# Will this change to a Trainium2 kernel pass its check?

The kernel runs 3 model parts in a row (switch, bloom560, glmedge) on the 8 cores of one Trainium2 chip. It is written with Tile and Bass and kept as a source tree under src/, which a build step joins into one file. The check builds it, runs it in the instruction-level simulator with the race detector on, and compares the outputs with a reference. The source before the change passes.

## The change

~~~diff
--- a/src/bloom560/attention.py
+++ b/src/bloom560/attention.py
@@ -1,8 +1,8 @@
 from src.bloom560.qkv import K, Q, TURNED, V, Projection
-from src.common.softmax import Units
+from src.common.softmax import Units, spread
 class Attention(Units):
-    order = [(h, 2 * c + i) for c in range(3) for h in range(2) for i in range(2)] + [(1, 7), (0, 7), (1, 6), (0, 6)]
-    units = [(h, i, 128 * i + 128) for h, i in order]
+    order = [(0, range(0, 4)), (1, range(0, 4)), (0, range(4, 8)), (1, range(7, 3, -1))]
+    units = [(h, i, 128 * i + 128) for h, tiles in order for i in tiles]
     on_dve = (1, 3, 5, 7, 9, 11, 13)
     def __init__(self, k, projections):
         super().__init__(k)
@@ -14,21 +14,19 @@
             for counter, tick in self.projections[c].ticks[m]:
                 counter.wait(self.k.nc.tensor, tick)
     def score(self, u):
-        if u % 4 == 0:
-            self.wait_for(u // 4, Q, K)
-        if u in (8, 9):
-            self.wait_for(u - 6, TURNED)
+        if u % 8 == 0:
+            self.wait_for(u // 8, Q, K)
+        if u == 9:
+            self.wait_for(1, TURNED)
         super().score(u)
     def turn(self, u, *only):
         if u == 1:
             self.wait_for(0, V)
         super().turn(u, *only)
     def mix(self, u):
-        if u % 4 == 0:
-            self.wait_for(u // 4, TURNED)
+        if u % 8 == 0:
+            self.wait_for(u // 8, TURNED)
         super().mix(u)
-    def place(self, u):
-        return 2 * self.units[u][0] + self.units[u][1] % 2
     def q(self, head, tile):
         return (self.k.a.qb2 if head else self.k.a.qa2)[:, 128 * tile : 128 * tile + 128]
     def bias(self, head, tile, n):
@@ -36,36 +34,25 @@
     def weights(self, p, j):
         return p[:, 128 * j : 128 * j + 128]
     def sent(self, g, i, n, turned, on_act):
-        pairs = []
-        for h in range(2):
-            lo, hi = max(i, 2 * h), min(i + n, 2 * h + 2)
-            if lo < hi:
-                out = self.k.a.mix2[64 * h : 64 * h + 64, 4 * (lo % 2) : 4 * (lo % 2 + hi - lo), 32 * g : 32 * g + 32]
-                pairs.append((out, turned[:, 128 * (lo - i) : 128 * (hi - i)].rearrange("p (s j) -> p s j", j=32)))
-        return pairs
+        return spread(self.k.a.mix2[64 * (g % 2) : 64 * (g % 2) + 64, :, 64 * (g // 2) : 64 * (g // 2) + 64], i, n, turned)
 def attention(k, biases):
     k.dve.wait(k.nc.scalar, biases)
     k.dve.wait(k.nc.vector, biases)
-    last = {}
-    zero, one, two, three = (Projection(k, c, banks, last) for c, banks in enumerate(((3, 1, 5, 7), (3, 1, 1, 3), (3, 1, 1, 1), (3, 3, 3, 3))))
-    for m in (K, Q):
-        zero.project(m)
-        zero.take(m)
-    zero.project(V)
-    Attention(k, (zero, one, two, three)).run({
-        (0, "score"): lambda: (zero.take(V), one.project(K)),
-        (1, "score"): lambda: (one.take(K), one.project(Q)),
-        (1, "mix"): zero.turn,
-        (2, "score"): lambda: (one.take(Q), one.project(V)),
-        (3, "score"): lambda: one.take(V),
-        (3, "turn"): one.turn,
-        (4, "score"): lambda: two.project(K),
-        (5, "score"): lambda: (two.take(K), two.project(Q)),
-        (6, "score"): lambda: (two.take(Q), two.project(V)),
-        (6, "mix"): lambda: (two.take(V), three.project(K)),
-        (7, "score"): lambda: (three.take(K), three.project(Q)),
-        (7, "turn"): two.turn,
-        (8, "score"): lambda: (three.take(Q), three.project(V)),
-        (8, "mix"): lambda: (three.take(V), three.turn()),
+    one, two = Projection(k, 0, (1, 0, 5, 7)), Projection(k, 1, (1, 3, 3, 3))
+    first, second = range(3), range(3, 6)
+    one.project(K)
+    one.take(K)
+    one.project(Q)
+    one.take(Q)
+    one.project(V, first)
+    Attention(k, (one, two)).run({
+        (1, "score"): lambda: (one.project(V, second), one.take(V)),
+        (2, "score"): lambda: two.project(K, first), (2, "turn"): one.turn,
+        (3, "score"): lambda: (two.project(K, second), two.take(K)),
+        (3, "mix"): lambda: two.project(Q, first, one.ticks[Q]),
+        (4, "turn"): lambda: two.project(Q, second), (5, "score"): lambda: two.take(Q),
+        (5, "turn"): lambda: two.project(V, first, two.ticks[K]),
+        (6, "turn"): lambda: two.project(V, second), (7, "score"): lambda: two.take(V),
+        (8, "score"): two.turn,
     })
 
--- a/src/bloom560/front.py
+++ b/src/bloom560/front.py
@@ -27,5 +27,5 @@
             last = nc.tensor.transpose(zt[:, 128 * t : 128 * t + 128], a.z2[:, 3 * i + t :: KIN], a.ident[:])
         k.pe.wait(eng, k.pe(last))
         out = a.z2t[:, :, 3 * i : 3 * i + 3, :].rearrange("p c k j -> p k c j")
-        counter(copy(out, zt.rearrange("p (k c j) -> p k c j", k=3, c=4)))
+        counter(copy(out, zt.rearrange("p (k c j) -> p k c j", k=3, c=2)))
 
--- a/src/bloom560/plan.py
+++ b/src/bloom560/plan.py
@@ -9,10 +9,10 @@
     **stack(W0 + 57_344, ("alibi2", [2, 1024], F32), end=WU2),
     **stack(
         A0,
-        ("y0b", [768], BF), ("z2", [768], BF), ("z2t", [4, 6, 32], BF), ("qa2", [1024], BF), ("qb2", [1024], BF), ("k2", [1024], BF),
+        ("y0b", [768], BF), ("z2", [768], BF), ("z2t", [2, 6, 64], BF), ("qa2", [1024], BF), ("qb2", [1024], BF), ("k2", [1024], BF),
         ("vt2", [1024], BF), ("v2", [8, 2, 65], BF), ("nat2", [4, 64], BF), end=A0 + 22_016,
     ),
-    **stack(A0 + 22_016, *((f"zall2_{c}", [8, 6, 32], BF) for c in range(4)), ("mix2", [8, 128], BF), ("got2", [8, 128], BF)),
+    **stack(A0 + 22_016, ("zall2_0", [8, 6, 64], BF), ("zall2_1", [8, 6, 64], BF), ("mix2", [8, 128], BF), ("got2", [8, 128], BF)),
     **stack(A0 + 22_016, ("hid2", [32, 128], BF), ("h3t", [8, 128], BF), ("z3", [1024], BF)),
     **stack(A0 + 38_944, ("y1b", [1024], BF), ("brow2", [2, 1024], BF), end=A0 + 45_088),
     **stack(
--- a/src/bloom560/qkv.py
+++ b/src/bloom560/qkv.py
@@ -2,44 +2,42 @@
 from src.common.arena import BF
 from src.common.kernel import ACTF, ALU
 Q, K, V, TURNED = range(4)
-N = 256
 class Projection:
-    def __init__(self, k, c, banks, last):
-        self.k, self.c, self.banks, self.ticks, self.last = k, c, banks, {}, last
-        self.cols, self.z = slice(N * c, N * c + N), getattr(k.a, f"zall2_{c}")[:].rearrange("p r k j -> p k r j")
-    def bank(self, m):
-        for counter, tick in self.last.get(self.banks[m], ()):
-            counter.wait(self.k.nc.tensor, tick)
-        return self.k.a.bank(self.banks[m])
-    def project(self, m):
+    def __init__(self, k, c, banks):
+        self.k, self.c, self.banks, self.ticks, self.projected = k, c, banks, {}, {}
+        self.z = (k.a.zall2_1 if c else k.a.zall2_0)[:]
+    def project(self, m, steps=range(KIN), free=()):
         a, nc = self.k.a, self.k.nc
-        out = self.bank(m)[:, 0:N].rearrange("p (r j) -> p r j", r=8)
-        for t in range(KIN):
-            last = nc.tensor.matmul(out, a.wqkv2[:, t, m, :], self.z[:, t, :, :], start=t == 0, stop=t == KIN - 1)
-        self.projected = self.k.pe(last)
+        for counter, tick in free:
+            counter.wait(nc.tensor, tick)
+        bank, z = a.bank(self.banks[m]), self.z.rearrange("p r k (b j) -> p k b r j", b=2)
+        for t in steps:
+            last = nc.tensor.matmul(bank.rearrange("p (b r j) -> p b r j", b=2, r=8), a.wqkv2[:, t, m, :], z[:, t, :, :, :], start=t == 0, stop=t == KIN - 1)
+        if steps[-1] == KIN - 1:
+            self.projected[m] = self.k.pe(last)
     def take(self, m):
-        k, a, v, s = self.k, self.k.a, self.k.nc.vector, self.k.nc.scalar
-        bank, head_a, head_b = a.bank(self.banks[m])[:, 0:N], slice(0, 64), slice(64, 128)
-        k.pe.wait(s if m == V else v, self.projected)
+        k, a, c, v, s = self.k, self.k.a, self.c, self.k.nc.vector, self.k.nc.scalar
+        cols, bank, head_a, head_b = slice(512 * c, 512 * c + 512), a.bank(self.banks[m]), slice(0, 64), slice(64, 128)
         if m == V:
-            ticks = [(k.act, k.act(s.activation(a.vt2[:, self.cols], bank, ACTF.Identity, bias=a.bias2[:, 2:3])))]
-        elif m == K:
-            ticks = [(k.dve, k.dve(v.tensor_scalar(a.k2[:, self.cols], bank, a.bias2[:, 1:2], None, op0=ALU.add)))]
-        else:
-            k.pe.wait(s, self.projected)
-            one = k.act(s.activation(a.qa2[head_a, self.cols], bank[head_a, :], ACTF.Identity, bias=a.bias2[head_a, 3:4], scale=0.125))
-            two = k.dve(v.tensor_scalar(a.qb2[head_b, self.cols], bank[head_b, :], a.bias2[head_b, 0:1], 0.125, op0=ALU.add, op1=ALU.mult))
-            ticks = [(k.act, one), (k.dve, two)]
-        self.ticks[m] = self.last[self.banks[m]] = ticks
+            k.pe.wait(s, self.projected[V])
+            self.ticks[V] = [(k.act, k.act(s.activation(a.vt2[:, cols], bank, ACTF.Identity, bias=a.bias2[:, 2:3])))]
+            return
+        k.pe.wait(v, self.projected[m])
+        if m == K:
+            self.ticks[K] = [(k.dve, k.dve(v.tensor_scalar(a.k2[:, cols], bank, a.bias2[:, 1:2], None, op0=ALU.add)))]
+            return
+        k.pe.wait(s, self.projected[Q])
+        one = k.act(s.activation(a.qa2[head_a, cols], bank[head_a, :], ACTF.Identity, bias=a.bias2[head_a, 3:4], scale=0.125))
+        two = k.dve(v.tensor_scalar(a.qb2[head_b, cols], bank[head_b, :], a.bias2[head_b, 0:1], 0.125, op0=ALU.add, op1=ALU.mult))
+        self.ticks[Q] = [(k.act, one), (k.dve, two)]
     def turn(self):
         k, a, c, nc = self.k, self.k.a, self.c, self.k.nc
         for counter, tick in self.ticks[V]:
             counter.wait(nc.tensor, tick)
-        self.bank(TURNED)
-        vt = a.bank(self.banks[TURNED], dtype=BF)[:, 0:N]
-        for i in range(2):
-            last = nc.tensor.transpose(vt[:, 128 * i : 128 * i + 128], a.vt2[:, N * c + 128 * i : N * c + 128 * i + 128], a.ident[:])
+        vt = a.bank(self.banks[TURNED], dtype=BF)[:, 0:512]
+        for i in range(4):
+            last = nc.tensor.transpose(vt[:, 128 * i : 128 * i + 128], a.vt2[:, 512 * c + 128 * i : 512 * c + 128 * i + 128], a.ident[:])
         k.pe.wait(nc.scalar, k.pe(last))
-        out = a.v2[:, 2 * c : 2 * c + 2, :, 0:64]
-        self.ticks[TURNED] = self.last[self.banks[TURNED]] = [(k.act, k.act(nc.scalar.copy(out, vt.rearrange("p (i h e) -> p i h e", i=2, h=2))))]
+        out = a.v2[:, 4 * c : 4 * c + 4, :, 0:64]
+        self.ticks[TURNED] = [(k.act, k.act(nc.scalar.copy(out, vt.rearrange("p (i h e) -> p i h e", i=4, h=2))))]
 
--- a/src/bloom560/sections.py
+++ b/src/bloom560/sections.py
@@ -22,7 +22,7 @@
 def attend(k):
     with section(
         k, "bloom_attention",
-        pe="ps ident vrows wraw2 ba2 wext2 bx2 wqkv2 zall2_0 zall2_1 zall2_2 zall2_3 vt2 qa2 qb2 k2 p2 pt2 v2 nat2 zeros",
+        pe="ps ident vrows wraw2 ba2 wext2 bx2 wqkv2 zall2_0 zall2_1 vt2 qa2 qb2 k2 p2 pt2 v2 nat2 zeros",
         act="ps zeros bias2 qa2 vt2 v2 s2 negm2 p2 pt2 mix2",
         dve="ps cols bias2 qa2 qb2 k2 v2 alibi2 negm2 s2 pt2 rec2 nat2 mix2",
         pool="strip3",
--- a/src/schedule.py
+++ b/src/schedule.py
@@ -17,8 +17,8 @@
         exchange(k, [(a.back_in[:], a.back[:])], rearrange=ROWS, sizes=dict(j=16))
         fallback(k, flag)
         bloom.begin(k)
-        quarters = enumerate((a.zall2_0, a.zall2_1, a.zall2_2, a.zall2_3))
-        exchange(k, [(out[:].rearrange("p r k j -> p r (k j)"), a.z2t[:, c, :, :].rearrange("p k j -> p (k j)")) for c, out in quarters], repeat="R p f -> S p R f")
+        halves = enumerate((a.zall2_0, a.zall2_1))
+        exchange(k, [(out[:].rearrange("p r k t -> p r (k t)"), a.z2t[:, c, :, :].rearrange("p k t -> p (k t)")) for c, out in halves], repeat="R p f -> S p R f")
         bloom.attend(k)
         y0.own()
         exchange(k, [(a.got2[:], a.mix2[:])], rearrange=HEADS)
~~~

## Review

The diff makes attention.py import spread from src.common.softmax and drops the place override of class Attention. Where are spread, place and Units defined, and which other files use them?

~~~text
$ grep -rnE 'spread|def place|\.place\(|Units|mix2|got2|zall2|z2t' src
src/bloom560/sections.py:15:        act="ps zeros y0b mv2 z2t",
src/bloom560/sections.py:18:        touch(k, pe="comb", act="z2t", dve="y0b z2")
src/bloom560/sections.py:21:        finished(k, k.dve, "z2t")
src/bloom560/sections.py:25:        pe="ps ident vrows wraw2 ba2 wext2 bx2 wqkv2 zall2_0 zall2_1 zall2_2 zall2_3 vt2 qa2 qb2 k2 p2 pt2 v2 nat2 zeros",
src/bloom560/sections.py:26:        act="ps zeros bias2 qa2 vt2 v2 s2 negm2 p2 pt2 mix2",
src/bloom560/sections.py:27:        dve="ps cols bias2 qa2 qb2 k2 v2 alibi2 negm2 s2 pt2 rec2 nat2 mix2",
src/bloom560/sections.py:31:        touch(k, pe="wqkv2", act="qa2 vt2 v2 p2", dve="k2 qb2 s2 mix2")
src/bloom560/sections.py:34:        rest(k, "z2t")
src/bloom560/sections.py:45:        pe="ps zeros ones brow2 ident y0b got2 wo2 z3 h3t hid2 y1b " + " ".join(f"wd2_{i}" for i in range(8)),
src/bloom560/sections.py:51:        rest(k, "mix2")
src/bloom560/front.py:29:        out = a.z2t[:, :, 3 * i : 3 * i + 3, :].rearrange("p c k j -> p k c j")
src/bloom560/plan.py:12:        ("y0b", [768], BF), ("z2", [768], BF), ("z2t", [4, 6, 32], BF), ("qa2", [1024], BF), ("qb2", [1024], BF), ("k2", [1024], BF),
src/bloom560/plan.py:15:    **stack(A0 + 22_016, *((f"zall2_{c}", [8, 6, 32], BF) for c in range(4)), ("mix2", [8, 128], BF), ("got2", [8, 128], BF)),
src/bloom560/outproj.py:19:            last = nc.tensor.matmul(a.ps[:, lo:hi], a.got2[:, r, :], a.wo2[:, r, lo:hi], start=False, stop=r == 7, skip_group_check=True)
src/bloom560/attention.py:2:from src.common.softmax import Units
src/bloom560/attention.py:3:class Attention(Units):
src/bloom560/attention.py:30:    def place(self, u):
src/bloom560/attention.py:43:                out = self.k.a.mix2[64 * h : 64 * h + 64, 4 * (lo % 2) : 4 * (lo % 2 + hi - lo), 32 * g : 32 * g + 32]
src/bloom560/qkv.py:9:        self.cols, self.z = slice(N * c, N * c + N), getattr(k.a, f"zall2_{c}")[:].rearrange("p r k j -> p k r j")
src/switch/attention.py:2:from src.common.softmax import Units, spread
src/switch/attention.py:4:class Attention(Units):
src/switch/attention.py:45:            return spread(k.a.mix1[0:64, :, 64 * g : 64 * g + 64], i, n, turned)
src/switch/attention.py:47:        return spread(Shifted(k.a.mix1[64:128, :, :], half * 64), i, n, turned)
src/schedule.py:20:        quarters = enumerate((a.zall2_0, a.zall2_1, a.zall2_2, a.zall2_3))
src/schedule.py:21:        exchange(k, [(out[:].rearrange("p r k j -> p r (k j)"), a.z2t[:, c, :, :].rearrange("p k j -> p (k j)")) for c, out in quarters], repeat="R p f -> S p R f")
src/schedule.py:24:        exchange(k, [(a.got2[:], a.mix2[:])], rearrange=HEADS)
src/common/softmax.py:5:def spread(half, i, n, turned):
src/common/softmax.py:14:class Units:
src/common/softmax.py:22:    def place(self, u):
src/common/softmax.py:25:        return (6 + u // 4 % 2 if u < self.last else 7 - u // 4 % 2), self.place(u)
src/common/softmax.py:85:    def places(self, first, n):
src/build.py:181:    def place(name):
~~~

Class Units and spread are both in src/common/softmax.py: spread at line 5, place at line 22, and line 25 picks banks 6 and 7 for output. How does Units use place, order its hooks score, turn and mix, and choose banks and slots?

~~~text
$ cat -n src/common/softmax.py | sed -n '1,80p'
1	from src.common.arena import BF
2	from src.common.kernel import ACTF, ALU
3	from src.common.warm import warm
4	COLUMNS = (slice(0, 65), slice(65, 130))
5	def spread(half, i, n, turned):
6	    if n == 4:
7	        return [(half.rearrange("p s (b j) -> p b s j", b=2), turned.rearrange("p (b s j) -> p b s j", b=2, s=8))]
8	    pairs, at = [], 0
9	    while n:
10	        m, b, s = 2 - i % 2 if n > 1 else 1, i // 2, 4 * (i % 2)
11	        pairs.append((half[:, s : s + 4 * m, 32 * b : 32 * b + 32], turned[:, at : at + 128 * m].rearrange("p (s j) -> p s j", j=32)))
12	        i, n, at = i + m, n - m, at + 128 * m
13	    return pairs
14	class Units:
15	    key = v = s = p = pt = nat = negm = rec = back = None
16	    units = on_dve = ()
17	    def __init__(self, k):
18	        self.k, self.t, self.last = k, {}, len(self.units) - 1
19	    def wait(self, engine, *key):
20	        counter, tick = self.t[key]
21	        counter.wait(engine, tick)
22	    def place(self, u):
23	        return self.units[u][1] % 4
24	    def mixed(self, u):
25	        return (6 + u // 4 % 2 if u < self.last else 7 - u // 4 % 2), self.place(u)
26	    def halves(self, u):
27	        n = self.units[u][2] // 128
28	        mid = (n + 1) // 2 if u == self.last else n
29	        return [(i, lo, hi, bank) for i, lo, hi, bank in ((0, 0, mid, 4 + u % 2), (1, mid, n, 0)) if lo < hi]
30	    def score(self, u):
31	        k, nc, (head, tile, n) = self.k, self.k.nc, self.units[u]
32	        if u >= 2:
33	            self.wait(nc.tensor, "max", u - 2)
34	        out = k.a.bank(2 * (u % 2), 2)
35	        for x in range(0, n, 512):
36	            last = nc.tensor.matmul(out[:, x : min(n, x + 512)], self.q(head, tile), self.key[:, x : min(n, x + 512)], start=True, stop=True)
37	        self.t["score", u] = k.pe, k.pe(last)
38	    def maximum(self, u):
39	        k, v, (head, tile, n) = self.k, self.k.nc.vector, self.units[u]
40	        self.wait(v, "score", u)
41	        if u >= 2:
42	            self.wait(v, "exp", u - 2, 0)
43	        self.t["max", u] = k.dve, k.dve(v.tensor_tensor_reduce(
44	            out=self.s[:, u % 2, 0:n], in0=k.a.bank(2 * (u % 2), 2)[:, 0:n], in1=self.bias(head, tile, n), scale=-1.0, scalar=3.0e38,
45	            op0=ALU.add, op1=ALU.min, accum_out=self.negm[:, u : u + 1],
46	        ))
47	    def exp(self, u):
48	        k, s = self.k, self.k.nc.scalar
49	        self.wait(s, "max", u)
50	        if u >= 2:
51	            self.wait(s, "turn", u - 2, 0)
52	        for i, lo, hi, _ in self.halves(u):
53	            x = slice(128 * lo, 128 * hi)
54	            self.t["exp", u, i] = k.act, k.act(s.activation(self.p[:, u % 2, x], self.s[:, u % 2, x], ACTF.Exp, bias=self.negm[:, u : u + 1], scale=-1.0))
55	    def turn(self, u, only=slice(None)):
56	        k, nc = self.k, self.k.nc
57	        for i, lo, hi, bank in self.halves(u)[only]:
58	            self.wait(nc.tensor, "exp", u, i)
59	            if u >= 2:
60	                self.wait(nc.tensor, *(("max", u - 1) if i else ("copy", u - 2, 0)))
61	            for j in range(lo, hi):
62	                last = nc.tensor.transpose(k.a.bank(bank, dtype=BF)[:, 128 * (j - lo) : 128 * (j - lo) + 128], self.weights(self.p[:, u % 2, :], j), k.a.ident[:])
63	            self.t["turn", u, i] = k.pe, k.pe(last)
64	    def copy(self, u):
65	        k, nc = self.k, self.k.nc
66	        on_dve = u in self.on_dve or u == self.last
67	        eng, c, copy = (nc.vector, k.dve, nc.vector.tensor_copy) if on_dve else (nc.scalar, k.act, nc.scalar.copy)
68	        for i, lo, hi, bank in self.halves(u):
69	            self.wait(eng, "turn", u, i)
70	            if u >= 2 and not i:
71	                self.wait(eng, "mix", u - 2)
72	            self.t["copy", u, i] = c, c(copy(self.pt[:, u % 2, 128 * lo : 128 * hi], k.a.bank(bank, dtype=BF)[:, 0 : 128 * (hi - lo)]))
73	    def mix(self, u):
74	        k, nc, (bank, place), taken = self.k, self.k.nc, self.mixed(u), COLUMNS[self.units[u][0]]
75	        if u % 4 == 0 and u >= 8:
76	            self.wait(nc.tensor, "sent", u - 8)
77	        if u == self.last:
78	            self.wait(nc.tensor, "sent", u - 7)
79	        out, v, n = k.a.bank(bank)[:, 128 * place : 128 * place + 65], self.v[:].rearrange("p j h e -> p j (h e)"), self.units[u][2] // 128
80	        for i, lo, hi, _ in self.halves(u):
~~~

Lines 24-34 show output banks 6 and 7, score banks 2*(u%2) and the next, and turn bank 4+u%2, with bank 0 for the second half of the last unit. What do the rest of mix, places, sent and run decide about order and about which hooks fire when?

~~~text
$ cat -n src/common/softmax.py | sed -n '80,145p'
80	        for i, lo, hi, _ in self.halves(u):
81	            self.wait(nc.tensor, "copy", u, i)
82	            for j in range(lo, hi):
83	                last = nc.tensor.matmul(out, self.pt[:, u % 2, 128 * j : 128 * j + 128], v[:, j, taken], start=j == 0, stop=j == n - 1)
84	        self.t["mix", u] = k.pe, k.pe(last)
85	    def places(self, first, n):
86	        lo = min(self.mixed(u)[1] for u in range(first, first + n))
87	        return slice(lo, lo + n)
88	    def normalize(self, first, n):
89	        k, v, at = self.k, self.k.nc.vector, self.places(first, n)
90	        out = k.a.bank(self.mixed(first)[0]).rearrange("p (u e) -> p u e", u=4)[:, at, :]
91	        self.wait(v, "mix", first + n - 1)
92	        k.dve.wait(v, k.dve(v.reciprocal(self.rec[:, at], out[:, :, 64])))
93	        self.t["nat", first] = k.dve, k.dve(v.tensor_tensor(self.nat[:, at, :], out[:, :, 0:64], self.rec[:, at].unsqueeze(2).broadcast_to([128, n, 64]), op=ALU.mult))
94	    def send(self, first, n, on_act=False):
95	        k, nc, at, head = self.k, self.k.nc, self.places(first, n), self.units[first][0]
96	        self.wait(nc.tensor, "nat", first)
97	        turned = k.a.bank(self.mixed(first)[0], dtype=BF)[0:64, 0:512]
98	        for u in range(at.start, at.stop):
99	            last = nc.tensor.transpose(turned[:, 128 * u : 128 * u + 128], self.nat[:, u, :], self.back[:])
100	        eng, c = (nc.scalar, k.act) if on_act else (nc.vector, k.dve)
101	        k.pe.wait(eng, k.pe(last))
102	        for out, in_ in self.sent(first // 4, at.start, n, turned[:, 128 * at.start : 128 * at.stop], on_act):
103	            last = self.deliver(eng, head, out, in_, on_act)
104	        self.t["sent", first] = c, c(last)
105	    def deliver(self, eng, head, out, in_, on_act):
106	        return eng.copy(out, in_) if on_act else eng.tensor_copy(out, in_)
107	    def run(self, beside):
108	        n = self.last + 1
109	        for step in range(n):
110	            at = lambda place: beside[step, place]() if (step, place) in beside else None
111	            self.score(step)
112	            self.maximum(step)
113	            if step >= 1:
114	                self.exp(step - 1)
115	            at("score")
116	            if step >= 2:
117	                self.turn(step - 2)
118	                self.copy(step - 2)
119	            at("turn")
120	            if step >= 3:
121	                self.mix(step - 3)
122	            at("mix")
123	            if step % 4 == 3 and step >= 7:
124	                self.normalize(step - 7, 4)
125	            if step % 4 == 0 and step >= 8:
126	                self.send(step - 8, 4)
127	        self.exp(n - 1)
128	        self.turn(n - 2)
129	        self.copy(n - 2)
130	        self.turn(n - 1, slice(0, 1))
131	        self.mix(n - 3)
132	        self.turn(n - 1, slice(1, 2))
133	        self.copy(n - 1)
134	        warm(self.k, 1, 1)
135	        self.send(n - 8, 4)
136	        self.mix(n - 2)
137	        self.normalize(n - 4, 3)
138	        self.mix(n - 1)
139	        self.send(n - 4, 3, on_act=True)
140	        self.normalize(n - 1, 1)
141	        self.send(n - 1, 1)
142	        warm(self.k, 1, 5)
~~~

Lines 75-78 show unchanged bank-reuse waits, lines 107-142 the unchanged order of the calls, and lines 5-13 with place tile%4 keep the same mix2 columns. Open hazards: projection banks 0, 1, 5, 7 and 3 against earlier readers; exchange counts with two pairs; mask and warm banks. What runs on the tensor engine in section bloom_attention before attention, listed in the diff with wraw2, wext2 and vrows?

~~~text
$ cat -n src/bloom560/sections.py | sed -n '1,56p'
1	from src.bloom560 import attention, front, load, mlp, outproj, prepare
2	from src.common.kernel import ACTF
3	from src.common.norm import LN_EXP
4	from src.common.order import finished, section
5	from src.common.stream import rest
6	from src.common.warm import touch, warm
7	from src.glmedge import front as glm_front
8	from src.glmedge import load as glm_load
9	from src.glmedge import mlp as glm_mlp
10	from src.switch import combine
11	def begin(k):
12	    with section(
13	        k, "bloom_norm",
14	        pe="ps comb back_in ident z2 zeros",
15	        act="ps zeros y0b mv2 z2t",
16	        dve="ps y0b st2 mv2 z2",
17	    ):
18	        touch(k, pe="comb", act="z2t", dve="y0b z2")
19	        k.act.wait(k.nc.scalar, k.act(k.nc.scalar.activation(k.a.y0b[:, 767:768], k.a.zeros[:, 0:1], ACTF.Copy)))
20	        front.norm(k, *combine.combine(k))
21	        finished(k, k.dve, "z2t")
22	def attend(k):
23	    with section(
24	        k, "bloom_attention",
25	        pe="ps ident vrows wraw2 ba2 wext2 bx2 wqkv2 zall2_0 zall2_1 zall2_2 zall2_3 vt2 qa2 qb2 k2 p2 pt2 v2 nat2 zeros",
26	        act="ps zeros bias2 qa2 vt2 v2 s2 negm2 p2 pt2 mix2",
27	        dve="ps cols bias2 qa2 qb2 k2 v2 alibi2 negm2 s2 pt2 rec2 nat2 mix2",
28	        pool="strip3",
29	    ):
30	        glm_front.constants(k)
31	        touch(k, pe="wqkv2", act="qa2 vt2 v2 p2", dve="k2 qb2 s2 mix2")
32	        biases = prepare.biases(k)
33	        warm(k, 3, 10)
34	        rest(k, "z2t")
35	        load.load_up(k, (6,))
36	        k.dve.wait(k.nc.sync, biases)
37	        load.load_up(k, (2, 7))
38	        load.load_row_biases(k)
39	        load.load_down(k, range(4))
40	        attention.attention(k, biases)
41	def feed(k):
42	    nc = k.nc
43	    with section(
44	        k, "bloom_mlp",
45	        pe="ps zeros ones brow2 ident y0b got2 wo2 z3 h3t hid2 y1b " + " ".join(f"wd2_{i}" for i in range(8)),
46	        act="ps zeros mv2 shift2 z3 h3t gm2f bm2f hid2 cols r3 gate3",
47	        dve="g3 g3f w3u",
48	    ):
49	        gain = glm_load.load_gain(k)
50	        touch(k, pe="wo2 wu2_0 wu2_3 wu2_6 wu2_2 wu2_7 wd2_0 wd2_1", act="hid2", dve="z3 h3t")
51	        rest(k, "mix2")
52	        late = load.load_down(k, range(4, 8))
53	        outproj.begin(k)
54	        warm(k, 2, 4)
55	        ticks = outproj.project(k)
56	        k.pe.wait(nc.sync, ticks[-1])
~~~

Lines 30-40 of sections.py show that prepare.biases(k), then warm(k, 3, 10), run before attention.attention(k, biases), so the first projection may meet PSUM readers there. Which PSUM banks do prepare.py, warm.py and the other bloom560 and common files use, and in which file is biases defined?

~~~text
$ grep -rnE '\.bank\(|a\.ps\[|\.ps\b|def biases|def warm|def touch|def rest|def finished|def section|def exchange' src
src/bloom560/mlp.py:9:        bank = a.bank(3 + g % 4)
src/bloom560/mlp.py:33:            last = nc.tensor.matmul(a.ps[:, lo:hi], a.hid2[:, m, :], w[:, m % 4, lo:hi], start=False, stop=m == FT - 1, skip_group_check=True)
src/bloom560/front.py:9:    v.bn_stats(out=a.st2[:, 0, :], in_=a.ps[:, 0:256])
src/bloom560/front.py:10:    two = dve(v.bn_stats(out=a.st2[:, 1, :], in_=a.ps[:, 256:512]))
src/bloom560/front.py:12:    three = act(s.copy(a.y0b[:, 512:768], a.ps[:, 512:768]))
src/bloom560/front.py:14:    rounded = act(s.copy(a.y0b[:, 0:512], a.ps[:, 0:512]))
src/bloom560/front.py:25:        zt = a.bank(2 + i, dtype=BF)[:, 0:384]
src/bloom560/outproj.py:7:    return k.nc.tensor.matmul(k.a.ps[:, lo : lo + 512], k.a.ones[0:1, :], k.a.brow2[0:1, i, lo : lo + 512], start=start, stop=False, skip_group_check=True)
src/bloom560/outproj.py:13:        nc.tensor.matmul(a.ps[:, lo:hi], a.ident[:], a.y0b[:, at : at + hi - lo], start=False, stop=False, skip_group_check=True)
src/bloom560/outproj.py:19:            last = nc.tensor.matmul(a.ps[:, lo:hi], a.got2[:, r, :], a.wo2[:, r, lo:hi], start=False, stop=r == 7, skip_group_check=True)
src/bloom560/outproj.py:27:        last = v.bn_stats(out=a.st2[:, i, :], in_=a.ps[:, lo:hi])
src/bloom560/outproj.py:34:    first = dve(v.tensor_scalar(a.z3[:, 0:512], a.ps[:, 0:512], a.mv2[:, 0:1], a.mv2[:, 1:2], op0=ALU.subtract, op1=ALU.mult))
src/bloom560/outproj.py:36:    second = act(s.activation(a.z3[:, 512:1024], a.ps[:, 512:1024], ACTF.Identity, bias=a.shift2[:], scale=a.mv2[:, 1:2]))
src/bloom560/outproj.py:41:        zt = a.bank(bank, dtype=BF).rearrange("p (i t) -> p i t", t=128)
src/bloom560/prepare.py:43:def biases(k):
src/bloom560/prepare.py:45:    pe.wait(v, pe(columns.turn(k, a.bank(7))))
src/bloom560/prepare.py:46:    cols = dve(v.tensor_copy(a.cols[:], a.bank(7).bitcast(BF)[:, 0 : columns.NT]))
src/bloom560/prepare.py:50:        out = a.bank(7)[:, m : m + 1]
src/bloom560/prepare.py:58:    dve.wait(v, dve(v.tensor_tensor(a.bias2[:, 0:3], a.bank(7)[:, 0:3], a.cols[:, at : at + 3], op=ALU.add)))
src/bloom560/qkv.py:13:        return self.k.a.bank(self.banks[m])
src/bloom560/qkv.py:16:        out = self.bank(m)[:, 0:N].rearrange("p (r j) -> p r j", r=8)
src/bloom560/qkv.py:22:        bank, head_a, head_b = a.bank(self.banks[m])[:, 0:N], slice(0, 64), slice(64, 128)
src/bloom560/qkv.py:38:        self.bank(TURNED)
src/bloom560/qkv.py:39:        vt = a.bank(self.banks[TURNED], dtype=BF)[:, 0:N]
src/switch/experts.py:8:        outs = {t: a.bank(bank)[:, 256 * (t % 2) : 256 * (t % 2) + SLOTS] for t in tiles}
src/switch/experts.py:25:        out, cols = a.bank((5, 6, 4, 7)[m % 4]), slice(128 * m, 128 * m + 128)
src/switch/experts.py:42:        first, second = a.bank(low)[:, 0 : hi - lo], a.bank(high)[:, 0 : hi - lo]
src/switch/experts.py:63:            out = a.bank(banks[h])[:, (hi - lo) * h * (lo > 0) : (hi - lo) * (h * (lo > 0) + 1)]
src/switch/experts.py:71:            k.act(nc.scalar.copy(a.back[:, :, lo:hi], a.bank(3).rearrange("p (h f) -> p h f", h=2)))
src/switch/fallback.py:8:    turned = a.bank(2, dtype=BF)[:, 0:768]
src/switch/fallback.py:19:        cols, out = slice(128 * m, 128 * m + 128), a.bank(3)
src/switch/fallback.py:28:            nc.tensor.matmul(a.ps[:, 2048 + lo : 2048 + hi], a.fhid[:], a.fd[:, lo:hi], start=m == 0, stop=m == FT - 1)
src/switch/fallback.py:31:        nc.vector.scalar_tensor_tensor(a.facc[:, lo:hi], a.ps[:, 2048 + lo : 2048 + hi], a.fgate[:], a.facc[:, lo:hi], op0=ALU.mult, op1=ALU.add)
src/switch/fallback.py:38:            nc.tensor.matmul(a.ps[:, lo:hi], a.ident[:], a.fterm[:, i, lo:hi], start=False, stop=i == 1, skip_group_check=True)
src/switch/route.py:12:    nc, a, v, dve, ps = k.nc, k.a, k.nc.vector, k.dve, k.a.bank(7)
src/switch/route.py:29:    nc, a, v, dve, pe, ps = k.nc, k.a, k.nc.vector, k.dve, k.pe, k.a.bank(7)
src/switch/route.py:62:    bank = a.bank(7, dtype=BF)
src/switch/front.py:44:                last = nc.tensor.transpose(a.bank(TURNED[c // 2], dtype=BF)[:, at : at + 128], a.x1all[:, i, c::KT], a.ident[:])
src/switch/front.py:52:            out, in_, g = a.h1t[:, c, 512 * n : 512 * n + 512], a.bank(TURNED[b], dtype=BF)[:, 512 * (c % 2) :][:, 0:512], a.ga1f[:, c : c + 1]
src/switch/outproj.py:9:        k.nc.tensor.matmul(k.a.ps[:, lo:hi], k.a.ident[:], k.a.xo[:, lo:hi], start=True, stop=False)
(80 lines in all)
~~~

prepare.py lines 45-58 use bank 7 only through those accesses, and one.turn now takes bank 7; front.py lines 9-14 read banks 0 and 1, which K and Q of the first projection now fill. What orders biases, the zero half of qa2 and qb2, and the reads of bank 7 against the tensor engine, and what else does biases set?

~~~text
$ cat -n src/bloom560/prepare.py | sed -n '1,75p'
1	from src.bloom560.config import BIG, KIN
2	from src.common import columns
3	from src.common.arena import BF
4	from src.common.kernel import ACTF, ALU
5	def zero(k):
6	    a, g = k.a, k.nc.gpsimd
7	    for tile in (a.gx2, a.bx2):
8	        g.memset(tile[:], 0.0)
9	    return k.pool(g.memset(a.wext2[:, :, 4:6, :], 0.0))
10	def pad(k):
11	    a, v = k.a, k.nc.vector
12	    k.act.wait(v, k.act.n)
13	    v.memset(a.qa2[64:128, :], 0.0)
14	    v.memset(a.qb2[0:64, :], 0.0)
15	    k.dve(v.memset(a.v2[:, :, :, 64:65], 1.0))
16	def alongside(k):
17	    a, g, v, s, pool, dve, act = k.a, k.nc.gpsimd, k.nc.vector, k.nc.scalar, k.pool, k.dve, k.act
18	    ints = a.alibi2[:, 1, :].bitcast(a.counti.dtype)
19	    pool.wait(v, pool(g.iota(ints, pattern=[[1, 1024]], base=-896, channel_multiplier=-1)))
20	    dve.wait(v, dve(v.tensor_scalar_mul(a.alibi2[:, 0, :], ints, a.slope2[:, 0:1])))
21	    yield
22	    scaled = dve(v.tensor_scalar_mul(a.alibi2[:, 1, :], ints, a.slope2[:, 1:2]))
23	    yield
24	    dve.wait(g, scaled)
25	    for h in range(2):
26	        out = a.alibi2[:, h, :]
27	        last = g.affine_select(out=out, in_=out, pattern=[[-1, 1024]], compare_op=ALU.is_ge, fill=-BIG, base=896, channel_multiplier=1)
28	    pool(last)
29	    for f, b in ((a.ga2f, a.ga2), (a.gx2f, a.gx2), (a.gm2f, a.gm2)):
30	        v.tensor_copy(f[:], b[:])
31	    cast = dve(v.tensor_copy(a.bm2f[:], a.bm2[:]))
32	    dve.wait(s, cast)
33	    dve.wait(v, cast)
34	    scaled = None
35	    for t in range(KIN + 1):
36	        if scaled is not None:
37	            act.wait(v, scaled)
38	            out = a.wqkv2[0:43, t - 1, :, :]
39	            dve(v.scalar_tensor_tensor(out, a.wext2[0:43, :, t - 1, :], a.gx2f[0:43, t - 1 : t], out, op0=ALU.mult, op1=ALU.add))
40	        if t < KIN:
41	            scaled = act(s.activation(a.wqkv2[:, t, :, :], a.wraw2[:, :, t, :], ACTF.Copy, scale=a.ga2f[:, t : t + 1]))
42	        yield
43	def biases(k):
44	    nc, a, v, pe, dve = k.nc, k.a, k.nc.vector, k.pe, k.dve
45	    pe.wait(v, pe(columns.turn(k, a.bank(7))))
46	    cols = dve(v.tensor_copy(a.cols[:], a.bank(7).bitcast(BF)[:, 0 : columns.NT]))
47	    dve.wait(nc.tensor, cols)
48	    pad(k)
49	    for m in range(3):
50	        out = a.bank(7)[:, m : m + 1]
51	        for t in range(KIN):
52	            nc.tensor.matmul(out, a.wraw2[:, m, t, :], a.ba2[:, t : t + 1], start=t == 0, stop=False)
53	        for t in range(KIN):
54	            last = nc.tensor.matmul(out, a.wext2[0:43, m, t, :], a.bx2[0:43, t : t + 1], start=False, stop=t == KIN - 1)
55	    pe.wait(v, pe(last))
56	    dve.wait(v, cols)
57	    at = columns.AT["bloom560_b_q"]
58	    dve.wait(v, dve(v.tensor_tensor(a.bias2[:, 0:3], a.bank(7)[:, 0:3], a.cols[:, at : at + 3], op=ALU.add)))
59	    return dve(v.tensor_scalar(a.bias2[:, 3:4], a.bias2[:, 0:1], 0.125, None, op0=ALU.mult))
~~~

The bank list shows front.py reading a.ps columns 0:512 and 512:768 at lines 9-14, the banks that K and Q of the first projection now overwrite first. Do lines of front.py order those vector and scalar reads before the tensor engine's z2 transposes, and does the copy into z2t agree with the new c=2 layout?

~~~text
$ cat -n src/bloom560/front.py | sed -n '1,31p'
1	from src.bloom560.config import EPS, KIN
2	from src.common.arena import BF
3	from src.common.kernel import ACTF, ALU
4	from src.common.warm import warm
5	def norm(k, first, rest):
6	    nc, a, v, s, dve, act = k.nc, k.a, k.nc.vector, k.nc.scalar, k.dve, k.act
7	    warm(k, 4, 8)
8	    k.pe.wait(v, first)
9	    v.bn_stats(out=a.st2[:, 0, :], in_=a.ps[:, 0:256])
10	    two = dve(v.bn_stats(out=a.st2[:, 1, :], in_=a.ps[:, 256:512]))
11	    k.pe.wait(s, rest)
12	    three = act(s.copy(a.y0b[:, 512:768], a.ps[:, 512:768]))
13	    dve.wait(s, two)
14	    rounded = act(s.copy(a.y0b[:, 0:512], a.ps[:, 0:512]))
15	    dve.wait(v, two)
16	    v.tensor_copy(a.st2[:, 3, :], a.st2[:, 0, :])
17	    act.wait(v, three)
18	    dve.wait(v, dve(v.bn_stats(out=a.st2[:, 2, :], in_=a.y0b[:, 512:768])))
19	    dve.wait(s, dve(v.bn_aggr(out=a.mv2[:], in_=a.st2[:, 0:4, :])))
20	    act.wait(s, act(s.activation(a.mv2[:, 1:2], a.mv2[:, 1:2], ACTF.Ln, bias=EPS)))
21	    act.wait(v, act(s.activation(a.mv2[:, 1:2], a.mv2[:, 1:2], ACTF.Exp, scale=-0.5)))
22	    act.wait(v, rounded)
23	    dve.wait(nc.tensor, dve(v.tensor_scalar(a.z2[:], a.y0b[:], a.mv2[:, 0:1], a.mv2[:, 1:2], op0=ALU.subtract, op1=ALU.mult)))
24	    for i, (eng, counter, copy) in enumerate(((s, act, s.copy), (v, dve, v.tensor_copy))):
25	        zt = a.bank(2 + i, dtype=BF)[:, 0:384]
26	        for t in range(3):
27	            last = nc.tensor.transpose(zt[:, 128 * t : 128 * t + 128], a.z2[:, 3 * i + t :: KIN], a.ident[:])
28	        k.pe.wait(eng, k.pe(last))
29	        out = a.z2t[:, :, 3 * i : 3 * i + 3, :].rearrange("p c k j -> p k c j")
30	        counter(copy(out, zt.rearrange("p (k c j) -> p k c j", k=3, c=4)))
~~~

front.py lines 9-23 put all reads of banks 0 and 1 listed there before z2, which the tensor engine waits for; prepare.py lines 57-59 put bank 7's read before biases, and score(0) waits for later vector work. project(V) and two.project now split one accumulation group around other tensor instructions. In which library lines does the group check, skip_group_check, stand?

~~~text
$ grep -rnE 'skip_group_check|pending_group|accumulation group|group_check' lib/concourse
(library or docs, not printed)
~~~

The library result pointed to a flag in bass_primitives_rust.pyi line 729 and mybir.pyi lines 988 and 1002, and to numerics/pe.py line 38, but those lines did not state the rule for a group. What do the chip and library pages state about accumulation groups left open while other matmuls or transposes run?

~~~text
$ grep -rnE '[Aa]ccumulat.*(group|bank|region|zero)|group.*(pending|start=|stop=)|2 ?KB zero|zero region|interleav' docs
(library or docs, not printed)
~~~

The grep pointed to memories/02-psum.md lines 105-169: an open group is tracked per bank and 32-partition quadrant, so tensor work in other banks does not break it. What do the unchanged lines of attention.py, its wait_for, q, bias and key, state for the new unit order?

~~~text
$ cat -n src/bloom560/attention.py | sed -n '1,50p'
1	from src.bloom560.qkv import K, Q, TURNED, V, Projection
2	from src.common.softmax import Units
3	class Attention(Units):
4	    order = [(h, 2 * c + i) for c in range(3) for h in range(2) for i in range(2)] + [(1, 7), (0, 7), (1, 6), (0, 6)]
5	    units = [(h, i, 128 * i + 128) for h, i in order]
6	    on_dve = (1, 3, 5, 7, 9, 11, 13)
7	    def __init__(self, k, projections):
8	        super().__init__(k)
9	        a, self.projections = k.a, projections
10	        self.key, self.v = a.k2, a.v2
11	        self.s, self.p, self.pt, self.nat, self.negm, self.rec, self.back = a.s2, a.p2, a.pt2, a.nat2, a.negm2, a.rec2, a.ident
12	    def wait_for(self, c, *what):
13	        for m in what:
14	            for counter, tick in self.projections[c].ticks[m]:
15	                counter.wait(self.k.nc.tensor, tick)
16	    def score(self, u):
17	        if u % 4 == 0:
18	            self.wait_for(u // 4, Q, K)
19	        if u in (8, 9):
20	            self.wait_for(u - 6, TURNED)
21	        super().score(u)
22	    def turn(self, u, *only):
23	        if u == 1:
24	            self.wait_for(0, V)
25	        super().turn(u, *only)
26	    def mix(self, u):
27	        if u % 4 == 0:
28	            self.wait_for(u // 4, TURNED)
29	        super().mix(u)
30	    def place(self, u):
31	        return 2 * self.units[u][0] + self.units[u][1] % 2
32	    def q(self, head, tile):
33	        return (self.k.a.qb2 if head else self.k.a.qa2)[:, 128 * tile : 128 * tile + 128]
34	    def bias(self, head, tile, n):
35	        return self.k.a.alibi2[:, head, 1024 - n : 1024]
36	    def weights(self, p, j):
37	        return p[:, 128 * j : 128 * j + 128]
38	    def sent(self, g, i, n, turned, on_act):
39	        pairs = []
40	        for h in range(2):
41	            lo, hi = max(i, 2 * h), min(i + n, 2 * h + 2)
42	            if lo < hi:
43	                out = self.k.a.mix2[64 * h : 64 * h + 64, 4 * (lo % 2) : 4 * (lo % 2 + hi - lo), 32 * g : 32 * g + 32]
44	                pairs.append((out, turned[:, 128 * (lo - i) : 128 * (hi - i)].rearrange("p (s j) -> p s j", j=32)))
45	        return pairs
46	def attention(k, biases):
47	    k.dve.wait(k.nc.scalar, biases)
48	    k.dve.wait(k.nc.vector, biases)
49	    last = {}
50	    zero, one, two, three = (Projection(k, c, banks, last) for c, banks in enumerate(((3, 1, 5, 7), (3, 1, 1, 3), (3, 1, 1, 1), (3, 3, 3, 3))))
~~~

The diff changes the exchange call in schedule.py from four pairs to two with repeat R p f -> S p R f, a call whose counts have not been printed. Where is exchange defined, and which lines of src use repeat, the pair list, ROWS or HEADS, so that a count tied to the number of pairs would show?

~~~text
$ grep -rnE 'exchange|repeat|HEADS|ROWS|def warm|bank=|def rest|def finished' src
src/switch/sections.py:109:        touch(k, pe="wo1", act="sent", dve="h1", bank=6, spare=5)
src/schedule.py:2:from src.common.exchange import Rows, blocks_to_rank0, exchange, on_rank0
src/schedule.py:6:HEADS, ROWS = "R p S t -> S p R t", "R (S j) a f -> S (R j) a f"
src/schedule.py:12:        exchange(k, [(a.got1[:], a.mix1[:])], rearrange=HEADS)
src/schedule.py:14:        exchange(k, [(a.sent_in[:], a.sent[:])], rearrange=ROWS, sizes=dict(j=16))
src/schedule.py:17:        exchange(k, [(a.back_in[:], a.back[:])], rearrange=ROWS, sizes=dict(j=16))
src/schedule.py:21:        exchange(k, [(out[:].rearrange("p r k j -> p r (k j)"), a.z2t[:, c, :, :].rearrange("p k j -> p (k j)")) for c, out in quarters], repeat="R p f -> S p R f")
src/schedule.py:24:        exchange(k, [(a.got2[:], a.mix2[:])], rearrange=HEADS)
src/schedule.py:27:        exchange(k, [(a.x4n[:], a.z4[1:32:2, :])], repeat="R j f -> S (R j) f")
src/schedule.py:31:        exchange(k, [(a.parts3_0[:], a.part3_0[:]), (a.parts3_1[:], a.part3_1[:])], rearrange="R (S j) f -> S (R j) f", sizes=dict(j=16))
src/common/warm.py:2:def warm(k, bank, n):
src/common/warm.py:6:def touch(k, pe="", act="", dve="", bank=7, spare=6):
src/common/stream.py:22:def rest(k, name):
src/common/order.py:16:def finished(k, counter, *names):
src/common/exchange.py:5:def exchange(k, parts, **pattern):
~~~

The lists showed exchange at src/common/exchange.py line 5, warm(k, bank, n) at warm.py line 2 and touch on banks 7 and 6 by default; attention.py lines 12-15 and 34-35 are independent of unit order. Does exchange count or size anything by the number of parts, and is its repeat form independent of the last dimension?

~~~text
$ cat -n src/common/exchange.py | sed -n '1,60p'
1	from concourse import mybir
2	from concourse.replica_groups import get_cc_xor_peer_info
3	from src.common.arena import BF
4	from src.common.kernel import CORES
5	def exchange(k, parts, **pattern):
6	    sent = k.nc.gpsimd.remote_dma_broadcast_local_sem_inc * len(parts)
7	    with k.tc.collective(replica_groups=CORES, shared_outs=[out for out, _ in parts], sems=len(parts) + 1) as cc:
8	        for (out, in_), sem in zip(parts, cc.sems):
9	            inc = cc.remote_dma_broadcast_einops(out, in_, remote_sem=sem, local_sem=cc.sems[-1], **pattern)
10	            cc.wait_inc(sem, inc, acquire=[out])
11	        cc.wait_inc(cc.sems[-1], sent, acquire_for_writing=[in_ for _, in_ in parts], block_collective=True)
12	def on_rank0(k, work):
13	    for arm in k.tc.SwitchCoreId([mybir.EngineType.SP], n=128):
14	        if arm.logical % 8 == 0:
15	            work()
16	def to_rank0(k, moves):
17	    tc = k.tc
18	    with tc.collective(replica_groups=CORES, shared_outs=[every for _, every, _ in moves], sems=len(moves), stream=moves[0][0].tensor.name) as cc:
19	        for arm in tc.SwitchCoreId([mybir.EngineType.Pool], n=128):
20	            rank = arm.logical % 8
21	            if rank:
22	                peer = get_cc_xor_peer_info(arm.logical, rank, node_id_4=arm.node_id_4)
23	                route = dict(pid=peer.peer_pid, routing_id=peer.peer_routing_id, dma_engine_mask=peer.peer_dma_mask)
24	                for (part, _, place), sem in zip(moves, cc.sems):
25	                    cc.remote_dma(place(rank), part, remote_sem=sem, **route)
26	                continue
27	            cc.wait_entry_barrier(synchronizes=[])
28	            masks = [get_cc_xor_peer_info(arm.logical ^ r, r, node_id_4=arm.node_id_4).peer_dma_mask for r in range(1, 8)]
29	            for (_, every, _), sem in zip(moves, cc.sems):
30	                cc.wait_inc(sem, sum(mask.bit_count() for mask in masks), acquire=[every])
31	class Rows:
32	    def __init__(self, k, tile, out):
33	        self.k, self.tile = k, tile
34	        self.every = k.nc.dram_tensor(f"{tile.name}_all", [8, 128, tile.shape[1]], BF)
35	        self.rows = out[:, :].rearrange("(b r j) f -> b r j f", b=4, r=8)
36	    def own(self):
37	        self.k.nc.sync.dma_start(out=self.rows[:, 0, :, :], in_=self.tile[:])
38	    def send(self):
39	        to_rank0(self.k, [(self.tile[:], self.every[:, :, :], lambda rank: self.every[rank, :, :])])
40	    def store(self):
41	        pieces = lambda rows: rows.rearrange("r j f -> r (j f)").rearrange("r (c e) -> c r e", e=2048)
42	        for b in range(4):
43	            self.k.nc.sync.dma_start(out=pieces(self.rows[b, 1:, :, :]), in_=pieces(self.every[1:, 32 * b : 32 * b + 32, :]))
44	def blocks_to_rank0(k, tiles, out):
45	    sync = k.nc.sync
46	    place = lambda every: lambda rank: every[16 * rank : 16 * rank + 16, :]
47	    for tile, _, cols in tiles:
48	        k.nc.scalar.dma_start(out=out[0:16, cols], in_=tile[0:16, :])
49	    to_rank0(k, [(tile[0:16, :], every[:, :], place(every)) for tile, every, _ in tiles])
50	    on_rank0(k, lambda: [sync.dma_start(out=out[16:, cols], in_=every[16:, :]) for _, every, cols in tiles])
~~~

exchange.py lines 6-10 scale the local count and the semaphores by len(parts), so two parts are counted consistently. The bank, layout and wait hazards came out closed on the printed lines for attention; the unprinted end of the bank list and the bodies of warm, touch and glm_front.constants stay open. Does the check of the changed kernel agree?

## Verdict

1. The change replaces four 256-token projections by two of 512 tokens, splits groups by KIN steps, reorders units and drops shared bank ticks.
2. Banks: K of the first uses bank 0, Q bank 1; front.py 9-23 order those norm reads before z2. score(0) waits for Q and K. The second Q refills bank 1 after one.ticks[Q]; score(8), the first even unit above 512 columns, waits for second Q. Bank 3 passes K, V, TURNED through two.ticks[K] and V ticks; score(9) waits for TURNED.
3. Bank 7: biases reads end at prepare.py 58; score(0) waits for later vector K before one.turn. mix(0) waits for TURNED before mix(4) reuses bank 7. Bank 5: turn(1) waits for V.
4. Open groups: 02-psum.md tracks them per bank and quadrant; softmax.py 24-34 and the bank lists in the diff place intervening work in other banks.
5. Order: softmax.py 107-142 issue each tick before its wait, so no cycle.
6. Layout: column 256b+32r+j matches k2 and v2. The places of units 12-15 are 3, 2, 1, 0, suiting normalize(12, 3); spread writes mix2 column 64(g//2)+32b+j.
7. exchange.py 6-10 scale with the parts.
8. The heaviest risk, bank reuse, comes out ordered. Open: warm, touch and glm_front.constants were unread; likely harmless.

Forecast: passes.

## The check

~~~text
tile_stack_switch_bloom560_glmedge.py: 40 modules, 1727 lines
Relative error of output 0 in the simulator: 4.140e-03
Relative error of output 1 in the simulator: 6.874e-03
Relative error of output 2 in the simulator: 7.981e-03
1 passed
~~~

## What the pass rests on

The changed kernel passed, so the question to the check was answered yes. By softmax.py lines 32-37 score(9) waits itself for max(7), while two.turn at (8, "score") lets the scalar engine copy bank 3. Without the wait at unit 9, does another wait still order that copy before score(9) writes bank 3?

The wait for TURNED at unit 9 guards bank 3. The scalar engine copies the transposed V of the second projection from bank 3 into v2 during step 8. score(9), 768 columns wide, writes its columns 512 to 767 into bank 3 one step later. The tensor engine's other waits in between, exp(6), copy(4), copy(5), nat(0) and max(7), are all for work of steps before that copy. Without it the scalar read and tensor write of bank 3 are unordered, so a data race should be reported.

~~~diff
--- a/src/bloom560/attention.py
+++ b/src/bloom560/attention.py
@@ -16,8 +16,6 @@
     def score(self, u):
         if u % 8 == 0:
             self.wait_for(u // 8, Q, K)
-        if u == 9:
-            self.wait_for(1, TURNED)
         super().score(u)
     def turn(self, u, *only):
         if u == 1:
~~~

Data race: the race detector likely raises RaceCondition on PSUM bank 3 between the scalar copy into v2 in two.turn and the matmul of score(9) at softmax.py line 36.

~~~text
tile_stack_switch_bloom560_glmedge.py: 40 modules, 1725 lines
E   concourse.bass_interp.WorkerRaceCondition: Worker process crashed during simulation: 1 (exit code 1), 2 (exit code 1), 3 (exit code 1), 4 (exit code 1), 5 (exit code 1), 6 (exit code 1), 7 (exit code 1), 8 (exit code 1)
E   Worker 1 raised bass_rust.PsumBankConflict: PSUM bank conflict (core 0): PE WRITE(ps) and the earlier Activation READ(ps) both use PSUM bank 3, partitions 0-31, and nothing orders them: the earlier instruction is Activation instruction #110 and engine PE is only synchronized with Activation instructions through #108. Two engines may not access one 2048-byte PSUM bank within the same 32-partition quadrant at the same time, reads included and whether or not their bytes overlap (here partitions 0-127 on Activation and 0-127 on PE): the bank is one single-ported RAM per partition and the hardware does not arbitrate. On trn2 the NEFF runs to completion and NRT reports TRAINIUM_NC_ERROR_TYPE_PSUM_COLLISION (NRT_EXEC_COMPLETED_WITH_ERR, code 1004), a colliding read can return corrupted data and a colliding Activation or DVE write is mostly dropped; measured for every pairing of a PE write, an Activation read or write and a DVE read or write in one block, clean across quadrants and across banks. Order the two with a semaphore wait, or put them on different banks. (neuron-cc's scheduler f
E   Prior Instruction I-2255 : ACT TensorCopy wait:S[pe]>=122 out=[dt.bfloat16@timed_kernel/v2_207_set+520:[[1040, 128], [65, 8], [1, 64]]] in=[dt.bfloat16@ps_set+3072:[[8192, 128], [1, 512]]]  update:S[act]++1 layer=timed_kernel
E   Current Instruction I-2272 :  PE Matmult out=[dt.float32@ps_set+1536:[[4096, 128], [1, 256]]] in=[dt.bfloat16@timed_kernel/k2_205_set+512:[[1024, 128], [1, 256]], dt.bfloat16@timed_kernel/qa2_203_set+640:[[1024, 128], [1, 128]]] start_tensor_calc=True stop_tensor_calc=True tile_size=(128, 128) tile_position=(0, 0)  update:S[pe]++1 layer=timed_kernel
E   Prior READ AP: PhysicalAccessPattern(ap=[[8192, 128], [1, 512]], offset=3072, dtype=dt.bfloat16, dynamic_ap_info=None, memref='ps', memsetref='ps_set', shape_register=None, bass_ap=None)
E   Current WRITE AP: PhysicalAccessPattern(ap=[[4096, 128], [1, 256]], offset=1536, dtype=dt.float32, dynamic_ap_info=None, memref='ps', memsetref='ps_set', shape_register=None, bass_ap=None)
E   Prior Instruction Traceback:
E     File "test_sim_stack_switch_bloom560_glmedge.py", line 1161, in test_tile_stack_switch_bloom560_glmedge
E       _rtest()
E     File "test_sim_stack_switch_bloom560_glmedge.py", line 867, in test_tile_stack_switch_bloom560_glmedge
E       _ret = tile_stack_switch_bloom560_glmedge_kernel(tc, ins, outs)
E     File "src/main.py:29, in tile_stack_switch_bloom560_glmedge_kernel
E       schedule__run(k)
E     File "src/schedule.py:22, in schedule__run
E       bloom560_sections__attend(k)
E     File "src/bloom560/sections.py:40, in bloom560_sections__attend
E       bloom560_attention__attention(k, biases)
E     File "src/bloom560/attention.py:46, in bloom560_attention__attention
E       bloom560_attention__Attention(k, (one, two)).run({
E     File "src/common/softmax.py:115, in run
E       at("score")
E     File "src/common/softmax.py:110, in <lambda>
E       at = lambda place: beside[step, place]() if (step, place) in beside else None
E     File "src/bloom560/qkv.py:42, in turn
E       self.ticks[bloom560_qkv__TURNED] = [(k.act, k.act(nc.scalar.copy(out, vt.rearrange("p (i h e) -> p i h e", i=4, h=2))))]
E   Current Instruction Traceback:
E     File "test_sim_stack_switch_bloom560_glmedge.py", line 1161, in test_tile_stack_switch_bloom560_glmedge
E       _rtest()
E     File "test_sim_stack_switch_bloom560_glmedge.py", line 867, in test_tile_stack_switch_bloom560_glmedge
E       _ret = tile_stack_switch_bloom560_glmedge_kernel(tc, ins, outs)
E     File "src/main.py:29, in tile_stack_switch_bloom560_glmedge_kernel
E       schedule__run(k)
E     File "src/schedule.py:22, in schedule__run
E       bloom560_sections__attend(k)
E     File "src/bloom560/sections.py:40, in bloom560_sections__attend
E       bloom560_attention__attention(k, biases)
E     File "src/bloom560/attention.py:46, in bloom560_attention__attention
E       bloom560_attention__Attention(k, (one, two)).run({
E     File "src/common/softmax.py:111, in run
E       self.score(step)
...
E       super().score(u)
E     File "src/common/softmax.py:36, in score
E       last = nc.tensor.matmul(out[:, x : min(n, x + 512)], self.q(head, tile), self.key[:, x : min(n, x + 512)], start=True, stop=True)
E   (The other workers' errors are in this exception's `raised`, and on stderr.)
1 failed
~~~

## Why

In the passing version, Projection.turn in src/bloom560/qkv.py has the scalar engine copy the transposed V of the second projection from bank 3 of ps into v2. score(9) in src/common/softmax.py then writes 256 columns of that bank, and the TURNED wait at unit 9 in src/bloom560/attention.py orders the two. Removing only that wait failed: worker 1 raised PsumBankConflict on this pair, with PE synchronized with Activation instructions through 108 while the copy was 110. The forecast had named RaceCondition. The runs do not isolate the other bank handovers, the layout or the two-part exchange.

To carry away: score(9) followed a wait for the TURNED copy out of bank 3 both in the source before the change and in the changed version that passed, and the version stripped of that wait failed.

Read before the verdict: src/common/softmax.py:1-80, src/common/softmax.py:80-145, src/bloom560/sections.py:1-56, src/bloom560/prepare.py:1-75, src/bloom560/front.py:1-31, src/bloom560/attention.py:1-50, src/common/exchange.py:1-60.
